# Will this change to a Trainium2 kernel pass its check?

The kernel runs 3 model parts in a row (switch, bloom560, glmedge) on the 8 cores of one Trainium2 chip. It is written with Tile and Bass and kept as a source tree under src/, which a build step joins into one file. The check builds it, runs it in the instruction-level simulator with the race detector on, and compares the outputs with a reference. The source before the change passes.

## The change

~~~diff
--- a/src/bloom/inputs.py
+++ b/src/bloom/inputs.py
@@ -1,13 +1,12 @@
 from src.bloom.config import D, KQ, MASKED, NEW, SPAN, TAIL
 from src.common.kinds import ALU, F32, P, bcast, rows
-from src.common.linear import accumulate
-from src.common.stream import Load, matrix, on_all_partitions
+from src.common.linear import accumulate, evacuate
+from src.common.stream import Load, matrix
 BL_LOADS = [
     Load("bl_wo", "experts", matrix("bloom560_w_o"), 4),
     Load("bl_up", "experts", matrix("bloom560_w_up"), 2),
-    Load("bl_bo", "bl.qkv", on_all_partitions("bloom560_b_o", D), 1),
-    Load("bl_bdown", "bl.qkv", on_all_partitions("bloom560_b_down", D), 1),
-    Load("bl_down", "bl.qkv", matrix("bloom560_w_down"), 4),
+    Load("bl_down", "bl.qkv", matrix("bloom560_w_down"), 4, (0, 12)),
+    Load("bl_down", "bl.proj", matrix("bloom560_w_down"), 4, (12, 16)),
 ]
 def clear_folded(env, b):
     for key, slot in (("tail", "bl_tail"), ("ga", "bl_ga"), ("ba", "bl_ba")):
@@ -27,6 +26,18 @@
         v = b[name]
         load(f"bloom560_{name[0]}_a", 1, v[:, 0, :], v[:, 1, :])
     env.w.group([tail] + [b[n] for n in ("wq", "wk", "wv", "ga", "ba")], dmas)
+def load_rows(env, b):
+    b["rows"] = env.sb("bl_rows")
+    env.w.group([b["rows"]], [(b["rows"][0:1, i, :], rows(env.ins[f"bloom560_b_{name}"], 0, [[D, 1], [1, D]]))
+                              for i, name in enumerate(("o", "down"))])
+def spread_rows(env, b):
+    for i, name in enumerate(("bo", "bdown")):
+        b[name] = env.sb("bl_" + name)
+        for n, on in ((0, "act"), (1, "dve")):
+            part = slice(n * 512, (n + 1) * 512)
+            ps = env.ps("low", [P, 512], F32)
+            accumulate(env, ps[:], [(env.consts.ones[0:1, :], b["rows"][0:1, i, part])])
+            evacuate(env, b[name][:, part], ps[:], on)
 def fold(env, b):
     nc = env.nc
     ps = env.ps("low", [P, 4], F32)
--- a/src/bloom/mlp.py
+++ b/src/bloom/mlp.py
@@ -26,15 +26,15 @@
         env.nc.scalar.copy(out=b["theirs"][theirs, part], in_=bank[theirs, 0:512])
         env.nc.vector.tensor_tensor(out=b["x2"][own, part], in0=bank[own, 0:512], in1=b["x2"][own, part], op=ALU.add)
     return use
-def swap(b, odd, ns):
+def swap(b, odd, n):
     own, theirs = (slice(0, HALF), slice(HALF, P))[::1 if odd else -1]
-    parts = [slice(n * 512, (n + 1) * 512) for n in ns]
-    b["link"].to_peer([(b["from"][own, part], b["theirs"][theirs, part]) for part in parts])
+    part = slice(n * 512, (n + 1) * 512)
+    return b["link"].to_peer(b["from"][own, part], b["theirs"][theirs, part])
 def finish(env, b, odd, n):
     own, part = slice(0, HALF) if odd else slice(HALF, P), slice(n * 512, (n + 1) * 512)
     return env.nc.vector.tensor_tensor(out=b["y1"][own, part], in0=b["x2"][own, part], in1=b["from"][own, part], op=ALU.add)
 def odd_tokens(env, b):
-    b["hid"], b["theirs"], b["turn"] = env.sb("bl_hid"), env.sb("bl_theirs"), 0
+    b["hid"], b["theirs"], b["y1"], b["turn"] = env.sb("bl_hid"), env.sb("bl_theirs"), env.sb("bl_y1"), 0
     env.w.open("bl.hot", env.arrived(b["pair"][:, 1]))
     tiles = iter(range(2 * KH))
     def folds(f, at):
@@ -51,23 +51,28 @@
         folds(f, {9: "dve", 11: "act", 13: "dve", 15: "act"})
     for n in range(2):
         use = sums(env, b, True, n)
-        for on in ("dve", "act", "dve") if n == 0 else ("act", "dve", "act"):
-            fold(env, next(tiles), on)
+        fold(env, next(tiles), "act" if n else "dve")
+        fold(env, next(tiles), "dve" if n else "act")
+        if n:
+            finish(env, b, True, 0)
+        fold(env, next(tiles), "act" if n else "dve")
         use()
+        if n == 0:
+            b["link"].run(swap(b, True, 0))
     assert not [*tiles]
-    swap(b, True, (0, 1))
-def even_tokens(env, b):
-    b["y1"] = env.sb("bl_y1")
+    b["link"].run(swap(b, True, 1), odd_half(env, b, 0))
+def odd_half(env, b, n):
+    part = slice(n * 512, (n + 1) * 512)
+    return b["link"].to_all(env.g["all"][:, part], b["y1"][0:HALF, part], [0, 1])
+def even_tokens(env, b, home):
     for f in range(AHEAD, KF):
         up(env, b, f, of_both(b, False), lambda h: h[:, 2:4, :][:, ::-1, :])
         if f == AHEAD:
-            for n in range(2):
-                finish(env, b, True, n)
+            finish(env, b, True, 1)
     env.nc.scalar.preload_act_table_set(EXP_LN)
-    mine = b["y1"][0:HALF, :]
-    b["odd_home"] = b["link"].from_ranks(env.g["all"][:], mine, [0, 1], b["every"][0:HALF, :, :])
+    b["link"].run(odd_half(env, b, 1), home("odd"))
     return sums(env, b, False, 0)
 def last_sums(env, b):
     sums(env, b, False, 1)()
-    swap(b, False, [1])
+    b["link"].run(swap(b, False, 1))
 
--- a/src/bloom/norm.py
+++ b/src/bloom/norm.py
@@ -35,7 +35,7 @@
 def residual(env, t, b):
     x = b["x"] = env.sb("bl_x")
     for to, n in ((0, 768), (768, 256)):
-        env.nc.gpsimd.tensor_tensor(out=x[:, to:to + n], in0=t["y0"][:, 0:n], in1=env.w["bl_bo"][:, 0, to:to + n], op=ALU.add)
+        env.nc.gpsimd.tensor_tensor(out=x[:, to:to + n], in0=t["y0"][:, 0:n], in1=b["bo"][:, to:to + n], op=ALU.add)
 def second_norm(env, row, x, out):
     gain, bias = env.vec["bloom560_g_m"], env.vec["bloom560_b_m"]
     row.close()
--- a/src/bloom/output.py
+++ b/src/bloom/output.py
@@ -1,18 +1,22 @@
 from src.bloom.mlp import HALF, finish
 from src.common.kinds import P
 from src.common.order import by_place
+def parts(env, b):
+    (odd, _), (even, _) = by_place(env.outs[1], "i r d")
+    return {"odd": (b["every"][0:HALF, :, :], b["y1"][0:HALF, :], odd)} | {
+        n: (b["every"][HALF:P, :, cols], b["y1"][HALF:P, cols], even[:, :, cols])
+        for n, cols in enumerate((slice(0, 512), slice(512, 1024)))}
+def home(env, b, part):
+    every, mine, _ = parts(env, b)[part]
+    return b["link"].home(every, mine)
 def early(env, b):
     finish(env, b, False, 0)
-    b["even_home"] = b["link"].home(b["every"][HALF:P, :, 0:512], b["y1"][HALF:P, 0:512])
+    b["link"].run(home(env, b, 0))
 def store_early(env, b):
-    (odd, _), (even, _) = by_place(env.outs[1], "i r d")
-    b["link"].store([(b["odd_home"], odd), (b["even_home"], even[:, :, 0:512])])
+    b["link"].store([(every, out) for every, _, out in (parts(env, b)[part] for part in ("odd", 0))])
 def last(env, b, g):
     finish(env, b, False, 1)
-    (_, _), (even, _) = by_place(env.outs[1], "i r d")
-    rest = b["every"][HALF:P, :, 512:1024]
-    b["link"].last_home([
-        (g["y"][:, :, :], g["sum"][:], env.outs[2][:, :].rearrange("t (r n) -> t r n", r=8)),
-        (rest, b["y1"][HALF:P, 512:1024], even[:, :, 512:1024])])
+    b["link"].last_home([(g["y"][:, :, :], g["sum"][:], env.outs[2][:, :].rearrange("t (r n) -> t r n", r=8)),
+                         parts(env, b)[1]])
     b["link"].close()
 
--- a/src/bloom/plan.py
+++ b/src/bloom/plan.py
@@ -18,8 +18,9 @@
     Slot("bl_slope", (2,), "sw.qkv", "bl.attn", "f32"),
     Slot("bl_gap_raw", (SPAN,), "sw.qkv", "sw.attn", "i32"),
     Slot("bl_bias", (2, SPAN), "sw.qkv", "bl.attn", "f32"),
-    Slot("bl_bo", (1, D), "bl.qkv", "bl.proj"),
-    Slot("bl_bdown", (1, D), "bl.qkv", "bl.proj"),
+    Slot("bl_rows", (2, D), "sw.proj", "bl.norm", parts=1),
+    Slot("bl_bo", (D,), "bl.norm", "bl.proj"),
+    Slot("bl_bdown", (D,), "bl.norm", "bl.proj"),
     Slot("bl_x", (D,), "bl.qkv", "bl.proj", "f32"),
     Slot("bl_stats", (4, 6), "sw.combine", "bl.proj", "f32"),
     Slot("bl_agg", (2,), "sw.combine", "bl.proj", "f32"),
@@ -36,7 +37,7 @@
     Slot("bl_hid", (KF, 256), "bl.hot", "bl.last"),
     Slot("bl_theirs", (D,), "bl.hot", "gl.out"),
     Slot("bl_from", (D,), "bl.proj", "gl.out"),
-    Slot("bl_y1", (D,), "bl.cold", "gl.out"),
+    Slot("bl_y1", (D,), "bl.hot", "gl.out"),
     Slot("bl_y1_every", (8, D), "bl.proj", "gl.out"),
 ]
 
--- a/src/bloom/project.py
+++ b/src/bloom/project.py
@@ -28,6 +28,6 @@
     keep_warm(env, 4, "wide")
     nc.scalar.preload_act_table(ACT.Gelu_apprx_tanh)
     mine, theirs = (b["pair"][:, who].rearrange("p k t -> p (k t)") for who in range(2))
-    b["link"].to_peer([(theirs, mine)])
-    nc.gpsimd.tensor_tensor(out=x2[:], in0=x2[:], in1=env.w["bl_bdown"][:, 0, :], op=ALU.add)
+    b["link"].run(b["link"].to_peer(theirs, mine))
+    nc.gpsimd.tensor_tensor(out=x2[:], in0=x2[:], in1=b["bdown"][:], op=ALU.add)
 
--- a/src/common/consts.py
+++ b/src/common/consts.py
@@ -14,8 +14,8 @@
         make_identity(nc, self.ident[:])
         self.warm = env.sb("c_warm")
         nc.vector.memset(self.warm[:], 0.0)
-        self.one = env.sb("c_one")
-        nc.vector.memset(self.one[:], 1.0)
+        self.ones = env.sb("c_ones")
+        nc.vector.memset(self.ones[:], 1.0)
     def select(self, name, cols, fill, keep, op, base, step, down):
         env, nc = self.env, self.env.nc
         tile = env.sb(name)
--- a/src/common/exchange.py
+++ b/src/common/exchange.py
@@ -19,39 +19,40 @@
     def __init__(self, env, buffers, count):
         self.env, self.guard = env, directed(env, buffers, count)
         self.cc = self.guard.__enter__()
-        self.sems = list(self.cc.sems)
+        self.sems, self.homes = list(self.cc.sems), {}
     def close(self):
         assert not self.sems
         self.guard.__exit__(None, None, None)
     def take(self, count=1):
         taken, self.sems = self.sems[:count], self.sems[count:]
         return taken
-    def to_peer(self, sends):
-        sems = self.take(len(sends))
+    def run(self, *steps):
         for arm in arms(self.env):
+            for send, _ in steps:
+                send(arm)
+        for _, behind in steps:
+            behind()
+    def to_peer(self, dst, src):
+        (sem,) = self.take()
+        def send(arm):
             peer, mask = peer_of(arm)
-            for sem, (dst, src) in zip(sems, sends):
-                self.cc.remote_dma(dst, src, remote_sem=sem, pid=peer.pnc, routing_id=peer.rid, dma_engine_mask=mask)
-        for sem, (dst, _) in zip(sems, sends):
-            self.cc.wait_inc(sem, 16, acquire=[dst])
-    def from_ranks(self, dst, src, senders, every):
-        recv, home = self.take(2)
+            self.cc.remote_dma(dst, src, remote_sem=sem, pid=peer.pnc, routing_id=peer.rid, dma_engine_mask=mask)
+        return send, lambda: self.cc.wait_inc(sem, 16, acquire=[dst])
+    def to_all(self, dst, src, senders):
+        (sem,) = self.take()
         rows = src.shape[0]
-        for arm in arms(self.env):
+        def send(arm):
             if rank_of(arm) in senders:
                 first = senders.index(rank_of(arm)) * rows
-                self.cc.remote_dma_fused(fan_out(arm, recv, dst[first:first + rows], src))
-            self.to_root(arm, home, every, src)
-        self.cc.wait_inc(recv, len(senders) * FAN_ENGINES, acquire=[dst])
-        return home, every
+                self.cc.remote_dma_fused(fan_out(arm, sem, dst[first:first + rows], src))
+        return send, lambda: self.cc.wait_inc(sem, len(senders) * FAN_ENGINES, acquire=[dst])
+    def home(self, every, mine):
+        (sem,) = self.take()
+        self.homes[every.tensor.name, str(every)] = sem
+        return lambda arm: self.to_root(arm, sem, every, mine), lambda: None
     def all_to_all(self, dst, src, pattern):
         (sem,) = self.take()
         self.cc.wait_inc(sem, self.cc.remote_dma_broadcast_einops(dst, src, remote_sem=sem, rearrange=pattern), acquire=[dst])
-    def home(self, every, mine):
-        (sem,) = self.take()
-        for arm in arms(self.env):
-            self.to_root(arm, sem, every, mine)
-        return sem, every
     def to_root(self, arm, sem, every, mine):
         root, mask = reach(arm, 0)
         self.cc.remote_dma(every[:, rank_of(arm), :], mine, remote_sem=sem, pid=root.pnc, routing_id=root.rid,
@@ -59,7 +60,8 @@
     def store(self, stores):
         for arm in arms(self.env):
             if not rank_of(arm):
-                for (sem, every), out in stores:
+                for every, out in stores:
+                    sem = self.homes[every.tensor.name, str(every)]
                     self.cc.wait_inc(sem, sum(engines_between(r, 0) for r in range(8)), acquire=[every])
                     self.env.nc.gpsimd.dma_start(out=out, in_=every)
     def last_home(self, sends):
--- a/src/common/plan.py
+++ b/src/common/plan.py
@@ -5,7 +5,7 @@
     Slot("c_mirror", (128,), "sw.norm", "sw.attn"),
     Slot("c_natural", (128,), "sw.qkv", "bl.norm"),
     Slot("c_placed", (128,), "sw.qkv", "bl.attn"),
-    Slot("c_one", (1,), "sw.norm", "gl.out"),
+    Slot("c_ones", (128,), "sw.norm", "bl.norm"),
     Slot("c_note", (1,), "sw.norm", "gl.out", bufs=2),
     Slot("c_warm", (512,), "sw.norm", "gl.out"),
     Slot("c_before", (128,), "sw.norm", "sw.combine"),
--- a/src/common/stream.py
+++ b/src/common/stream.py
@@ -1,6 +1,6 @@
 from dataclasses import dataclass
 from typing import Callable
-from src.common.kinds import P, rows
+from src.common.kinds import P
 from src.common.order import after
 RING = 6
 @dataclass
@@ -16,8 +16,6 @@
         w = w[:, :] if tile is None else w[tile, :, :]
         return w.rearrange("(k p) c -> p k c", p=P)
     return source
-def on_all_partitions(name, width):
-    return lambda env: rows(env.ins[name], 0, [[0, P], [width, 1], [1, width]])
 class Stream:
     def __init__(self, env, loads):
         self.env, self.loads, self.tiles, self.turn = env, loads, {}, 0
--- a/src/glm/inputs.py
+++ b/src/glm/inputs.py
@@ -1,7 +1,9 @@
 from src.common.stream import Load, matrix
 GL_LOADS = [
     Load("gl_gate", "bl.qkv", matrix("glmedge_w_gate"), 4),
-    Load("gl_up", "bl.proj", matrix("glmedge_w_up"), 4),
-    Load("gl_down", "bl.hot", matrix("glmedge_w_down"), 2),
+    Load("gl_up", "bl.proj", matrix("glmedge_w_up"), 4, (0, 8)),
+    Load("gl_up", "bl.hot", matrix("glmedge_w_up"), 4, (8, 16)),
+    Load("gl_down", "bl.hot", matrix("glmedge_w_down"), 2, (0, 4)),
+    Load("gl_down", "gl.hidden", matrix("glmedge_w_down"), 2, (4, 6)),
 ]
 
--- a/src/glm/prep.py
+++ b/src/glm/prep.py
@@ -7,7 +7,9 @@
     g["ht"] = [env.sb(f"gl_ht{half}") for half in range(2)]
     for half, on in ((0, "dve"), (1, "act")):
         flipped = transpose_blocks(env, "low" if half else "mid", g["all"][:, half * 512:(half + 1) * 512], 4)
-        evacuate(env, g["ht"][half][:], flipped[:], on)
+        copied = evacuate(env, g["ht"][half][:], flipped[:], on)
+        if half == 0:
+            env.w.open("gl.hidden", copied)
 def scales(env, g):
     sums = env.sb("gl_sums")
     for half, on in ((0, "dve"), (1, "act")):
--- a/src/schedule.py
+++ b/src/schedule.py
@@ -74,6 +74,7 @@
     sw_combine.output(env, t, first, bl_norm.watch_first(env, t))
 def while_tokens_travel(env):
     sw_route.turn_pickers(env, env.t)
+    bl_inputs.load_rows(env, env.b)
     keep_warm(env, 10)
     bl_inputs.fold(env, env.b)
 def bloom(env):
@@ -81,7 +82,8 @@
     env.enter("bl.norm")
     bl_norm.first_norm(env, t, b)
     bl_qkv.share(env, b)
-    keep_warm(env, 22)
+    bl_inputs.spread_rows(env, b)
+    keep_warm(env, 18)
     env.enter("bl.qkv")
     rest_of_v = bl_qkv.project(env, b)
     bl_norm.residual(env, t, b)
@@ -97,13 +99,13 @@
     env.enter("bl.hot")
     bl_mlp.odd_tokens(env, b)
     env.enter("bl.cold")
-    b["use"] = bl_mlp.even_tokens(env, b)
+    b["use"] = bl_mlp.even_tokens(env, b, lambda part: bl_output.home(env, b, part))
 def glm(env):
     b, g = env.b, env.g
     env.enter("gl.hidden")
     gl_prep.turn(env, g)
     b["use"]()
-    bl_mlp.swap(b, False, [0])
+    b["link"].run(bl_mlp.swap(b, False, 0))
     gl_prep.scales(env, g)
     env.t["store_y0"]()
     bl_output.early(env, b)
~~~

## Review

The change rewrites the remote exchange helper, tile lifetimes and load stages. Which order of phases does the schedule run?

~~~text
$ cat -n src/schedule.py | sed -n '1,80p'
1	from src.bloom import attend as bl_attend
2	from src.bloom import inputs as bl_inputs
3	from src.bloom import mlp as bl_mlp
4	from src.bloom import norm as bl_norm
5	from src.bloom import output as bl_output
6	from src.bloom import project as bl_project
7	from src.bloom import qkv as bl_qkv
8	from src.bloom.plan import BL_SLOTS
9	from src.common.env import Env
10	from src.common.linear import keep_warm
11	from src.common.plan import COMMON_SLOTS, attention_slots
12	from src.common.vectors import LATE
13	from src.glm import down as gl_down
14	from src.glm import hidden as gl_hidden
15	from src.glm import inputs as gl_inputs
16	from src.glm import output as gl_output
17	from src.glm import prep as gl_prep
18	from src.glm.plan import GL_SLOTS
19	from src.switch import attend as sw_attend
20	from src.switch import combine as sw_combine
21	from src.switch import experts as sw_experts
22	from src.switch import inputs as sw_inputs
23	from src.switch import project as sw_project
24	from src.switch import qkv as sw_qkv
25	from src.switch import route as sw_route
26	from src.switch.plan import SW_SLOTS
27	ORDER = ["sw.norm", "sw.qkv", "sw.attn", "sw.proj", "sw.combine", "bl.norm", "bl.qkv", "bl.attn", "bl.proj", "bl.hot",
28	         "bl.cold", "gl.hidden", "gl.down", "bl.last", "gl.out"]
29	def run(tc, ins, outs):
30	    slots = COMMON_SLOTS + SW_SLOTS + BL_SLOTS + GL_SLOTS + attention_slots("sw") + attention_slots("bl")
31	    env = Env(tc, ins, outs, slots, ORDER, sw_inputs.SW_LOADS + bl_inputs.BL_LOADS + gl_inputs.GL_LOADS)
32	    with tc.manual_schedule():
33	        switch(env)
34	        bloom(env)
35	        glm(env)
36	    env.close()
37	def switch(env):
38	    t, b = env.t, env.b
39	    env.enter("sw.norm")
40	    sw_inputs.load_tokens(env, t)
41	    sw_inputs.load_attention(env, t)
42	    env.find_core()
43	    env.consts.first()
44	    sw_inputs.load_tables(env, t)
45	    sw_inputs.load_own(env, t)
46	    late = env.vec.load(LATE, "v_late_rows")
47	    env.w.open("start")
48	    sw_qkv.norm(env, t)
49	    sw_qkv.gained_weights(env, t)
50	    env.consts.rest()
51	    sw_attend.prepare(env, t)
52	    bl_inputs.clear_folded(env, b)
53	    bl_inputs.load_folded(env, b)
54	    env.enter("sw.qkv")
55	    sw_qkv.project(env, t)
56	    env.consts.orders()
57	    bl_inputs.alibi(env, b)
58	    env.enter("sw.attn")
59	    t["v"] = env.sb("sw_v")
60	    sw_attend.attend(env, t, sw_qkv.values(env, t))
61	    sw_attend.swap(env, t)
62	    env.enter("sw.proj")
63	    env.vec.turn(LATE, late, "v_late")
64	    keep_warm(env, 3, "wide")
65	    sw_route.busiest(env, t)
66	    sw_route.setup(env, t)
67	    keep_warm(env, 5)
68	    sw_project.project_out(env, t)
69	    first = sw_experts.one_round(env, t, meanwhile=lambda: while_tokens_travel(env))
70	    env.enter("sw.combine")
71	    sw_combine.more_rounds(env, t)
72	    bl_qkv.open_share(env, b)
73	    keep_warm(env, 13, "wide")
74	    sw_combine.output(env, t, first, bl_norm.watch_first(env, t))
75	def while_tokens_travel(env):
76	    sw_route.turn_pickers(env, env.t)
77	    keep_warm(env, 10)
78	    bl_inputs.fold(env, env.b)
79	def bloom(env):
80	    t, b = env.t, env.b
~~~

The order is ORDER at lines 27 and 28, with gl.hidden after bl.cold and bl.last after gl.down; while_tokens_travel is handed to sw_experts.one_round at line 69. What do the remaining lines of src/schedule.py call in bloom and glm?

~~~text
$ cat -n src/schedule.py | sed -n '79,140p'
79	def bloom(env):
80	    t, b = env.t, env.b
81	    env.enter("bl.norm")
82	    bl_norm.first_norm(env, t, b)
83	    bl_qkv.share(env, b)
84	    keep_warm(env, 22)
85	    env.enter("bl.qkv")
86	    rest_of_v = bl_qkv.project(env, b)
87	    bl_norm.residual(env, t, b)
88	    sw_combine.publish(env, t)
89	    env.enter("bl.attn")
90	    bl_attend.attend(env, b, rest_of_v)
91	    bl_attend.swap(env, b)
92	    keep_warm(env, 12)
93	    env.enter("bl.proj")
94	    gl_output.clear(env, env.g)
95	    bl_project.open_link(env, b, env.g)
96	    bl_project.project_out(env, b)
97	    env.enter("bl.hot")
98	    bl_mlp.odd_tokens(env, b)
99	    env.enter("bl.cold")
100	    b["use"] = bl_mlp.even_tokens(env, b)
101	def glm(env):
102	    b, g = env.b, env.g
103	    env.enter("gl.hidden")
104	    gl_prep.turn(env, g)
105	    b["use"]()
106	    bl_mlp.swap(b, False, [0])
107	    gl_prep.scales(env, g)
108	    env.t["store_y0"]()
109	    bl_output.early(env, b)
110	    gl_hidden.hidden(env, g)
111	    env.enter("gl.down")
112	    bl_output.store_early(env, b)
113	    gl_down.down(env, g)
114	    gl_output.spread(env, b, g)
115	    env.enter("bl.last")
116	    bl_mlp.last_sums(env, b)
117	    env.enter("gl.out")
118	    gl_output.total(env, g)
119	    bl_output.last(env, b, g)
~~~

How do the load stream classes in src/common/stream.py treat a Load with a stage, a count and a range?

~~~text
$ cat -n src/common/stream.py | sed -n '1,80p'
1	from dataclasses import dataclass
2	from typing import Callable
3	from src.common.kinds import P, rows
4	from src.common.order import after
5	RING = 6
6	@dataclass
7	class Load:
8	    slot: str
9	    window: str
10	    source: Callable
11	    step: int
12	    part: tuple = (0, None)
13	def matrix(name, tile=None):
14	    def source(env):
15	        w = env.ins[name]
16	        w = w[:, :] if tile is None else w[tile, :, :]
17	        return w.rearrange("(k p) c -> p k c", p=P)
18	    return source
19	def on_all_partitions(name, width):
20	    return lambda env: rows(env.ins[name], 0, [[0, P], [width, 1], [1, width]])
21	class Stream:
22	    def __init__(self, env, loads):
23	        self.env, self.loads, self.tiles, self.turn = env, loads, {}, 0
24	        self.sems = [env.tc.alloc_semaphore(f"stream{i}") for i in range(RING)]
25	    def group(self, tiles, dmas, behind=None):
26	        sem = self.sems[self.turn % RING]
27	        self.turn += 1
28	        with self.env.tc.tile_critical(name="loads", done={(sem, 16 * len(dmas)): tiles}) as section:
29	            for dst, src in dmas:
30	                self.env.nc.sync.dma_start(out=dst, in_=src).then_inc(sem, 16)
31	        if behind is not None:
32	            after(self.env, section, behind)
33	    def open(self, window, behind=None):
34	        for load in self.loads:
35	            if load.window == window:
36	                src = load.source(self.env)
37	                if load.slot not in self.tiles:
38	                    self.tiles[load.slot] = self.env.sb(load.slot)
39	                dst, (first, last) = self.tiles[load.slot], load.part
40	                steps = [slice(k, k + load.step) for k in range(first, last or src.shape[1], load.step)]
41	                self.group([dst], [(dst[:, k, :], src[:, k, :]) for k in steps], behind)
42	    def __getitem__(self, slot):
43	        return self.tiles[slot]
~~~

Stream.group in src/common/stream.py lines 25 to 32 takes one of six semaphores in turn and calls after() for the optional instruction behind; open() at lines 33 to 41 issues each Load whose window matches. The hazards are semaphores reused in the ring and tile lifetimes. What do the moved finish and swap calls in src/bloom/mlp.py read and write?

~~~text
$ cat -n src/bloom/mlp.py | sed -n '1,75p'
1	from src.bloom.config import KD, KF
2	from src.common.consts import EXP_LN
3	from src.common.kinds import ACT, ALU, F32, P
4	from src.common.linear import accumulate
5	from src.glm.config import KH
6	from src.glm.fold import fold
7	AHEAD = 8
8	HALF = P // 2
9	def up(env, b, f, tokens, blocks):
10	    b["turn"] += 1
11	    bank = env.ps("low" if b["turn"] % 2 else "mid", [P, 2, HALF], F32)
12	    accumulate(env, bank[:], ((env.w["bl_up"][:, k, f * P:(f + 1) * P], tokens(k)) for k in range(KD)))
13	    env.nc.scalar.activation(out=blocks(b["hid"][:, f, :].rearrange("p (a t) -> p a t", t=HALF)), in_=bank[:],
14	                             func=ACT.Gelu_apprx_tanh, bias=env.vec["bloom560_b_up"][:, f:f + 1])
15	def of(b, who):
16	    return lambda k: b["pair"][:, who, k, :].rearrange("p (a t) -> p a t", t=HALF)
17	def of_both(b, odd):
18	    part = slice(0, HALF) if odd else slice(HALF, P)
19	    return lambda k: b["pair"][:, :, k, part]
20	def sums(env, b, odd, n):
21	    part, cols = slice(n * 512, (n + 1) * 512), slice(0, P) if odd else slice(P, 2 * P)
22	    bank = env.ps("wide", [P, 1024], F32)
23	    accumulate(env, bank[:, 0:512], ((b["hid"][:, f, cols], env.w["bl_down"][:, f, part]) for f in range(KF)))
24	    def use():
25	        own, theirs = (slice(0, HALF), slice(HALF, P))[::1 if odd else -1]
26	        env.nc.scalar.copy(out=b["theirs"][theirs, part], in_=bank[theirs, 0:512])
27	        env.nc.vector.tensor_tensor(out=b["x2"][own, part], in0=bank[own, 0:512], in1=b["x2"][own, part], op=ALU.add)
28	    return use
29	def swap(b, odd, ns):
30	    own, theirs = (slice(0, HALF), slice(HALF, P))[::1 if odd else -1]
31	    parts = [slice(n * 512, (n + 1) * 512) for n in ns]
32	    b["link"].to_peer([(b["from"][own, part], b["theirs"][theirs, part]) for part in parts])
33	def finish(env, b, odd, n):
34	    own, part = slice(0, HALF) if odd else slice(HALF, P), slice(n * 512, (n + 1) * 512)
35	    return env.nc.vector.tensor_tensor(out=b["y1"][own, part], in0=b["x2"][own, part], in1=b["from"][own, part], op=ALU.add)
36	def odd_tokens(env, b):
37	    b["hid"], b["theirs"], b["turn"] = env.sb("bl_hid"), env.sb("bl_theirs"), 0
38	    env.w.open("bl.hot", env.arrived(b["pair"][:, 1]))
39	    tiles = iter(range(2 * KH))
40	    def folds(f, at):
41	        if f in at:
42	            fold(env, next(tiles), at[f])
43	    for f in range(AHEAD):
44	        up(env, b, f, of(b, 0), lambda h: h[:, 0::3, :])
45	        folds(f, {0: "dve", 3: "dve", 6: "dve"})
46	    for f in range(AHEAD):
47	        up(env, b, f, of(b, 1), lambda h: h[:, 1:3, :])
48	        folds(f, {1: "act", 4: "dve", 6: "act"})
49	    for f in range(AHEAD, KF):
50	        up(env, b, f, of_both(b, True), lambda h: h[:, 0:2, :])
51	        folds(f, {9: "dve", 11: "act", 13: "dve", 15: "act"})
52	    for n in range(2):
53	        use = sums(env, b, True, n)
54	        for on in ("dve", "act", "dve") if n == 0 else ("act", "dve", "act"):
55	            fold(env, next(tiles), on)
56	        use()
57	    assert not [*tiles]
58	    swap(b, True, (0, 1))
59	def even_tokens(env, b):
60	    b["y1"] = env.sb("bl_y1")
61	    for f in range(AHEAD, KF):
62	        up(env, b, f, of_both(b, False), lambda h: h[:, 2:4, :][:, ::-1, :])
63	        if f == AHEAD:
64	            for n in range(2):
65	                finish(env, b, True, n)
66	    env.nc.scalar.preload_act_table_set(EXP_LN)
67	    mine = b["y1"][0:HALF, :]
68	    b["odd_home"] = b["link"].from_ranks(env.g["all"][:], mine, [0, 1], b["every"][0:HALF, :, :])
69	    return sums(env, b, False, 0)
70	def last_sums(env, b):
71	    sums(env, b, False, 1)()
72	    swap(b, False, [1])
~~~

finish reads the b["x2"] and b["from"] halves at lines 33 to 35. One more link semaphore is taken, since odd_half runs twice. How many does open_link in src/bloom/project.py request, and which buffers does it guard?

~~~text
$ cat -n src/bloom/project.py | sed -n '1,40p'
1	from src.bloom.config import D
2	from src.bloom.norm import RowStats, second_norm
3	from src.common.exchange import Link
4	from src.common.kinds import ACT, ALU
5	from src.common.linear import accumulate, halves, keep_warm
6	def open_link(env, b, g):
7	    b["pair"], b["from"], b["every"] = env.sb("bl_pair"), env.sb("bl_from"), env.sb("bl_y1_every")
8	    env.nc.gpsimd.memset(b["every"][64:128, :, 512:1024], 0.0)
9	    b["link"] = Link(env, [b["pair"][:, 1].rearrange("p k t -> p (k t)"), b["from"][:], g["all"][:], g["parts"][:, :, :],
10	                           b["every"][:, :, :], g["y"][:, :, :]], 11)
11	def project_out(env, b):
12	    nc = env.nc
13	    x2, row = env.sb("bl_x2"), RowStats(env)
14	    def product(ps, n):
15	        first, _ = accumulate(env, ps[:], (
16	            (b["mix_in"][:, c, :], env.w["bl_wo"][:, c, n * 512:(n + 1) * 512]) for c in range(8)))
17	        if n == 0:
18	            env.w.open("bl.proj", first)
19	    def residual(ps, n):
20	        part = slice(n * 512, (n + 1) * 512)
21	        nc.vector.tensor_tensor(out=x2[:, part], in0=ps[:], in1=b["x"][:, part], op=ALU.add)
22	        for at in (0, 256):
23	            row.take(x2[:, n * 512 + at:n * 512 + at + 256])
24	    halves(env, D, product, residual)
25	    b["x2"] = x2
26	    keep_warm(env, 10, "wide")
27	    second_norm(env, row, x2, b["pair"][:, 0])
28	    keep_warm(env, 4, "wide")
29	    nc.scalar.preload_act_table(ACT.Gelu_apprx_tanh)
30	    mine, theirs = (b["pair"][:, who].rearrange("p k t -> p (k t)") for who in range(2))
31	    b["link"].to_peer([(theirs, mine)])
32	    nc.gpsimd.tensor_tensor(out=x2[:], in0=x2[:], in1=env.w["bl_bdown"][:, 0, :], op=ALU.add)
~~~

open_link at src/bloom/project.py lines 9 and 10 asks for 11 semaphores and guards pair, from, all, parts, every and y. How does src/common/exchange.py take, wait and close, and does last_home or all_to_all take more?

~~~text
$ cat -n src/common/exchange.py | sed -n '1,80p'
1	from concourse.bass import Dst, RemoteDMATransfer, Src
2	from src.common.kinds import GROUPS
3	from src.common.routes import CROSSING, ENGINE_PAIRS, FAN_ENGINES, arms, engines_between, peer_of, rank_of, reach
4	class Broadcasts:
5	    def __init__(self, env, buffers, stream=None):
6	        self.guard = env.tc.collective(replica_groups=GROUPS, shared_outs=buffers, sems=len(buffers), stream=stream)
7	        self.buffers, self.cc = buffers, self.guard.__enter__()
8	    def send(self, sources, kind, pattern):
9	        counts = [self.cc.remote_dma_broadcast_einops(dst, src, remote_sem=sem, **{kind: pattern})
10	                  for sem, dst, src in zip(self.cc.sems, self.buffers, sources)]
11	        for sem, inc, dst in zip(self.cc.sems, counts, self.buffers):
12	            self.cc.wait_inc(sem, inc, acquire=[dst])
13	        self.guard.__exit__(None, None, None)
14	def all_to_all(env, dst, src, pattern):
15	    Broadcasts(env, [dst]).send([src], "rearrange", pattern)
16	def directed(env, shared, sems=1):
17	    return env.tc.collective(replica_groups=GROUPS, shared_outs=shared, sems=sems, alternate_barrier_sems=True)
18	class Link:
19	    def __init__(self, env, buffers, count):
20	        self.env, self.guard = env, directed(env, buffers, count)
21	        self.cc = self.guard.__enter__()
22	        self.sems = list(self.cc.sems)
23	    def close(self):
24	        assert not self.sems
25	        self.guard.__exit__(None, None, None)
26	    def take(self, count=1):
27	        taken, self.sems = self.sems[:count], self.sems[count:]
28	        return taken
29	    def to_peer(self, sends):
30	        sems = self.take(len(sends))
31	        for arm in arms(self.env):
32	            peer, mask = peer_of(arm)
33	            for sem, (dst, src) in zip(sems, sends):
34	                self.cc.remote_dma(dst, src, remote_sem=sem, pid=peer.pnc, routing_id=peer.rid, dma_engine_mask=mask)
35	        for sem, (dst, _) in zip(sems, sends):
36	            self.cc.wait_inc(sem, 16, acquire=[dst])
37	    def from_ranks(self, dst, src, senders, every):
38	        recv, home = self.take(2)
39	        rows = src.shape[0]
40	        for arm in arms(self.env):
41	            if rank_of(arm) in senders:
42	                first = senders.index(rank_of(arm)) * rows
43	                self.cc.remote_dma_fused(fan_out(arm, recv, dst[first:first + rows], src))
44	            self.to_root(arm, home, every, src)
45	        self.cc.wait_inc(recv, len(senders) * FAN_ENGINES, acquire=[dst])
46	        return home, every
47	    def all_to_all(self, dst, src, pattern):
48	        (sem,) = self.take()
49	        self.cc.wait_inc(sem, self.cc.remote_dma_broadcast_einops(dst, src, remote_sem=sem, rearrange=pattern), acquire=[dst])
50	    def home(self, every, mine):
51	        (sem,) = self.take()
52	        for arm in arms(self.env):
53	            self.to_root(arm, sem, every, mine)
54	        return sem, every
55	    def to_root(self, arm, sem, every, mine):
56	        root, mask = reach(arm, 0)
57	        self.cc.remote_dma(every[:, rank_of(arm), :], mine, remote_sem=sem, pid=root.pnc, routing_id=root.rid,
58	                           dma_engine_mask=mask)
59	    def store(self, stores):
60	        for arm in arms(self.env):
61	            if not rank_of(arm):
62	                for (sem, every), out in stores:
63	                    self.cc.wait_inc(sem, sum(engines_between(r, 0) for r in range(8)), acquire=[every])
64	                    self.env.nc.gpsimd.dma_start(out=out, in_=every)
65	    def last_home(self, sends):
66	        sems = self.take(len(sends))
67	        for arm in arms(self.env):
68	            for sem, (every, mine, _) in zip(sems, sends):
69	                self.to_root(arm, sem, every, mine)
70	            if not rank_of(arm):
71	                for sem, (every, _, _) in zip(sems, sends):
72	                    self.cc.wait_inc(sem, sum(engines_between(r, 0) for r in range(8)), acquire=[every])
73	        for queue, (every, _, out) in zip((self.env.nc.sync, self.env.nc.scalar), sends):
74	            queue.dma_start(out=out, in_=every)
75	def fan_out(arm, recv, slot, src):
76	    near, far = ([pair for pair in ENGINE_PAIRS if bool(pair & CROSSING) == crosses] for crosses in (False, True))
77	    sends = []
78	    for to in range(8):
79	        core, _ = reach(arm, to)
80	        mask = (near if to // 4 == rank_of(arm) // 4 else far).pop()
~~~

exchange.py line 27 slices self.sems without checking, and last_home zips at lines 66 to 74, so a short list could drop a send silently. The changed count must be worked out. Which lines in src use the link, take semaphores, or touch consts.one and b["every"]?

~~~text
$ grep -rnE '"link"\]|\.take\(|consts\.one|\.all_to_all\(|"every"|c_one|"odd_home"|"even_home"|from_ranks|to_peer|directed\(' src
src/bloom/norm.py:22:        t["row"].take(t["y0"][:, n * 384:(n + 1) * 384])
src/bloom/norm.py:24:            t["row"].take(t["y0"][:, 0:256])
src/bloom/output.py:6:    b["even_home"] = b["link"].home(b["every"][HALF:P, :, 0:512], b["y1"][HALF:P, 0:512])
src/bloom/output.py:9:    b["link"].store([(b["odd_home"], odd), (b["even_home"], even[:, :, 0:512])])
src/bloom/output.py:13:    rest = b["every"][HALF:P, :, 512:1024]
src/bloom/output.py:14:    b["link"].last_home([
src/bloom/output.py:17:    b["link"].close()
src/bloom/mlp.py:32:    b["link"].to_peer([(b["from"][own, part], b["theirs"][theirs, part]) for part in parts])
src/bloom/mlp.py:68:    b["odd_home"] = b["link"].from_ranks(env.g["all"][:], mine, [0, 1], b["every"][0:HALF, :, :])
src/bloom/project.py:7:    b["pair"], b["from"], b["every"] = env.sb("bl_pair"), env.sb("bl_from"), env.sb("bl_y1_every")
src/bloom/project.py:8:    env.nc.gpsimd.memset(b["every"][64:128, :, 512:1024], 0.0)
src/bloom/project.py:9:    b["link"] = Link(env, [b["pair"][:, 1].rearrange("p k t -> p (k t)"), b["from"][:], g["all"][:], g["parts"][:, :, :],
src/bloom/project.py:10:                           b["every"][:, :, :], g["y"][:, :, :]], 11)
src/bloom/project.py:23:            row.take(x2[:, n * 512 + at:n * 512 + at + 256])
src/bloom/project.py:31:    b["link"].to_peer([(theirs, mine)])
src/common/consts.py:17:        self.one = env.sb("c_one")
src/common/plan.py:8:    Slot("c_one", (1,), "sw.norm", "gl.out"),
src/common/exchange.py:16:def directed(env, shared, sems=1):
src/common/exchange.py:20:        self.env, self.guard = env, directed(env, buffers, count)
src/common/exchange.py:29:    def to_peer(self, sends):
src/common/exchange.py:30:        sems = self.take(len(sends))
src/common/exchange.py:37:    def from_ranks(self, dst, src, senders, every):
src/common/exchange.py:38:        recv, home = self.take(2)
src/common/exchange.py:48:        (sem,) = self.take()
src/common/exchange.py:51:        (sem,) = self.take()
src/common/exchange.py:66:        sems = self.take(len(sends))
src/common/exchange.py:85:    with directed(env, [every[:, :, :]]) as cc:
src/glm/output.py:9:    b["link"].all_to_all(g["parts"][:], g["part"][:], "R p (S n) -> S p R n")
~~~

The printed lines show the callers: one to_peer, three swaps, from_ranks, home, all_to_all in src/glm/output.py line 9, and last_home. The old need is 11; the new one, with two odd_half steps and home, reaches 12. consts.one has no user besides consts.py line 17 in the printed patterns. Another hazard is memory: the new bl_rows, the earlier start of bl_bo and bl_bdown (bl.norm) and of bl_y1 (bl.hot), and c_ones, which is larger than c_one but ends at bl.norm instead of gl.out. Where does the placement code read a Slot's first and last phase?

~~~text
$ grep -rnE 'Slot\b|def sb|def ps|def enter|\.first|\.last\b|SBUF|LIMIT|parts=|budget|place' src/common
src/common/arena.py:5:SBUF_BYTES = 212_863 // 32 * 32
src/common/arena.py:10:class Slot:
src/common/arena.py:21:def place(slots, order):
src/common/arena.py:23:    spans = {s.name: (at[s.first], at[s.last]) for s in slots}
src/common/arena.py:25:    placed, offsets = [], {}
src/common/arena.py:28:        taken = sorted((o, o + n) for o, n, c, d in placed if c <= b and a <= d)
src/common/arena.py:34:        assert off + s.bytes * s.bufs <= SBUF_BYTES, f"{s.name}: {off} + {s.bytes * s.bufs} bytes do not fit"
src/common/arena.py:35:        placed.append((off, s.bytes * s.bufs, a, b))
src/common/arena.py:41:        self.offsets = place(slots, order)
src/common/arena.py:46:    def enter(self, stage):
src/common/arena.py:49:    def sbuf(self, name):
src/common/arena.py:52:        live = self.order[self.order.index(s.first):self.order.index(s.last) + 1]
src/common/arena.py:58:    def psum(self, name, shape, dtype):
src/common/pipe.py:25:        for place, (engine, step) in enumerate(steps):
src/common/pipe.py:28:            mark = self.raise_count((kind, place, engine), step(*args))
src/common/pipe.py:30:    def sum_behind(self, bank, pairs, engine, place, before):
src/common/pipe.py:34:                env.nc.tensor.wait_ge(env.pipe_sem(("step", place, engine, self.set)), before + i + 1)
src/common/order.py:4:def by_place(out, dims):
src/common/consts.py:36:        self.placed = self.one_hot("c_placed", [(0, P // 2, -1, -2, 1), (P // 2, P, 0, -2, 1)])
src/common/plan.py:1:from src.common.arena import Slot
src/common/plan.py:4:    Slot("c_ident", (128,), "sw.norm", "gl.out"),
src/common/plan.py:5:    Slot("c_mirror", (128,), "sw.norm", "sw.attn"),
src/common/plan.py:6:    Slot("c_natural", (128,), "sw.qkv", "bl.norm"),
src/common/plan.py:7:    Slot("c_placed", (128,), "sw.qkv", "bl.attn"),
src/common/plan.py:8:    Slot("c_one", (1,), "sw.norm", "gl.out"),
src/common/plan.py:9:    Slot("c_note", (1,), "sw.norm", "gl.out", bufs=2),
src/common/plan.py:10:    Slot("c_warm", (512,), "sw.norm", "gl.out"),
src/common/plan.py:11:    Slot("c_before", (128,), "sw.norm", "sw.combine"),
src/common/plan.py:12:    Slot("c_block", (128,), "sw.norm", "sw.combine"),
src/common/plan.py:13:    Slot("c_raw", (128,), "sw.norm", "sw.attn", "i32"),
src/common/plan.py:14:    Slot("c_count", (128,), "sw.norm", "sw.combine", "f32"),
src/common/plan.py:15:    Slot("c_eps0", (1,), "sw.norm", "gl.hidden", "f32"),
src/common/plan.py:16:    Slot("c_eps1", (1,), "sw.norm", "bl.proj", "f32"),
src/common/plan.py:17:    Slot("v_late_rows", (128,), "sw.norm", "sw.proj"),
src/common/plan.py:18:    Slot("v_late", (count(LATE),), "sw.proj", "bl.cold", "f32"),
src/common/plan.py:23:        Slot(f"{layer}_at_s", (1024,), stage, stage, "f32", bufs=3),
src/common/plan.py:24:        Slot(f"{layer}_at_p", (1024,), stage, stage, bufs=3),
src/common/plan.py:25:        Slot(f"{layer}_at_pt", (8, 128), stage, stage, bufs=3),
src/common/plan.py:26:        Slot(f"{layer}_at_top", (1,), stage, stage, "f32", bufs=4),
src/common/plan.py:27:        Slot(f"{layer}_at_sum", (2,), stage, stage, "f32", bufs=4),
(49 lines in all)
~~~

The grep shows that placement lives in src/common/arena.py lines 5 to 58 and asserts the size at line 34. How does it choose an offset, refuse a size, and check the stage in sbuf?

~~~text
$ cat -n src/common/arena.py | sed -n '1,72p'
1	from dataclasses import dataclass
2	from math import prod
3	from concourse import mybir
4	from src.common.kinds import BF16, F32, P
5	SBUF_BYTES = 212_863 // 32 * 32
6	SIZE = {"bf16": 2, "f32": 4, "i32": 4}
7	BANKS = {"wide": (0, 2, 2), "mid": (4, 1, 2), "low": (6, 1, 2)}
8	BANK_BYTES = 2048
9	@dataclass
10	class Slot:
11	    name: str
12	    shape: tuple
13	    first: str
14	    last: str
15	    dtype: str = "bf16"
16	    bufs: int = 1
17	    parts: int = P
18	    @property
19	    def bytes(self):
20	        return -(-prod(self.shape) * SIZE[self.dtype] // 32) * 32
21	def place(slots, order):
22	    at = {stage: i for i, stage in enumerate(order)}
23	    spans = {s.name: (at[s.first], at[s.last]) for s in slots}
24	    assert len(spans) == len(slots), "two slots have one name"
25	    placed, offsets = [], {}
26	    for s in sorted(slots, key=lambda s: (spans[s.name][0] - spans[s.name][1], -s.bytes * s.bufs)):
27	        a, b = spans[s.name]
28	        taken = sorted((o, o + n) for o, n, c, d in placed if c <= b and a <= d)
29	        off = 0
30	        for lo, hi in taken:
31	            if off + s.bytes * s.bufs <= lo:
32	                break
33	            off = max(off, hi)
34	        assert off + s.bytes * s.bufs <= SBUF_BYTES, f"{s.name}: {off} + {s.bytes * s.bufs} bytes do not fit"
35	        placed.append((off, s.bytes * s.bufs, a, b))
36	        offsets[s.name] = off
37	    return offsets
38	class Arena:
39	    def __init__(self, env, slots, order):
40	        self.slots = {s.name: s for s in slots}
41	        self.offsets = place(slots, order)
42	        self.types = {"bf16": BF16, "f32": F32, "i32": mybir.dt.int32}
43	        self.pool = env.stack.enter_context(env.tc.tile_pool(name="arena", bufs=1))
44	        self.banks = env.stack.enter_context(env.tc.psum_pool(name="banks", bufs=1))
45	        self.order, self.now, self.count = list(order), 0, 0
46	    def enter(self, stage):
47	        self.now += 1
48	        assert self.order[self.now - 1] == stage, f"stage {stage} is out of order"
49	    def sbuf(self, name):
50	        s = self.slots[name]
51	        now = self.order[self.now - 1]
52	        live = self.order[self.order.index(s.first):self.order.index(s.last) + 1]
53	        assert now in live, f"{name} lives in {live}, not in {now}"
54	        self.count += 1
55	        return self.pool.tile(
56	            [s.parts, *s.shape], self.types[s.dtype], name=f"{name}_{self.count}", tag=name, bufs=s.bufs,
57	            offset=self.offsets[name])
58	    def psum(self, name, shape, dtype):
59	        first, banks, bufs = BANKS[name]
60	        self.count += 1
61	        assert prod(shape[1:]) * (4 if dtype == F32 else 2) <= banks * BANK_BYTES
62	        return self.banks.tile(
63	            shape, dtype, name=f"{name}_{self.count}", tag=name, bufs=bufs, offset=first * BANK_BYTES,
64	            padded_shape=[P, banks * BANK_BYTES // (4 if dtype == F32 else 2)] if len(shape) == 2 else None)
~~~

arena.py lines 21 to 37 place by lifetime then size, refusing what exceeds SBUF_BYTES, and line 53 checks the stage at allocation. The stream ring of six semaphores gains groups. What do the pages in docs say of tile_critical with done?

~~~text
$ grep -rnE 'done=|`done`' docs
(library or docs, not printed)
~~~

The docs grep pointed to docs/trainium-docs/programming-models/02-tile.md lines 140 to 160. How do sections with done share one semaphore, and is the reuse ordered?

~~~text
$ cat -n docs/trainium-docs/programming-models/02-tile.md | sed -n '138,166p'
(library or docs, not printed)
~~~

Line 157 of 02-tile.md says of a semaphore listed under done= that its increments are held back until the section before has completed its count; stream.py lists its ring semaphores in this way. The link takes 12 semaphores against 11 in open_link. Still open are the PSUM order, the full placement and the text of the homes key. Does the check fail on the dropped last send of y1?

## Verdict

1. The change splits the odd send in two, moves both bias rows to PE broadcasts, and splits loads.
2. The link semaphores are the heaviest risk. Before: to_peer 1, odd swaps 2, from_ranks 2, even swap 1, home 1, all_to_all 1, last swap 1, last_home 2, total 11, as project.py line 10 asks. After: to_peer 1, odd swaps 2, odd_half 2, home odd 1, even swap 1, home 0 1, all_to_all 1, last swap 1, last_home 2, total 12, while line 10 is unchanged.
3. exchange.py line 27 slices without a check, so last_home at line 66 gets one semaphore. zip at lines 68 and 71 drops the second entry, parts(env, b)[1], and line 24 still passes. Neither its send nor its wait is issued.
4. Line 73 zips queues with sends, so the block is stored anyway. project.py line 8 set every[64:128, :, 512:1024] to zero, so the read is of written memory and the even tokens' columns 512 to 1023 come out as zero.
5. Ring semaphores: by 02-tile.md line 157, increments of a semaphore listed under done= are held back until the section before has completed its count. Stages: arena.py line 53 admits each new sb. c_one has no reader in the grep.
6. Open: the full placement below 212832 bytes was not worked out, nor the PSUM order in spread_rows, nor the text of the homes key; each weighs less than step 3.

Forecast: wrong values.

## The check

~~~text
tile_stack_switch_bloom560_glmedge.py: 43 modules, 1704 lines
Relative error of output 0 in the simulator: 3.939e-03
Relative error of output 1 in the simulator: 4.995e-01
Relative error of output 2 in the simulator: 7.617e-03
E   AssertionError: relative error 4.994728e-01 > 2e-2 in output 1
E   assert 0.4994728455025107 < 0.02
1 failed
~~~

## Finding the cause

The run gave relative error 0.4995 in output 1 and small errors in outputs 0 and 2, which agrees with a quarter of output 1 being lost. Do the lines of the changed exchange.py still take slots by an unchecked slice and pair sends by zip?

~~~text
$ cat -n src/common/exchange.py | sed -n '18,78p'
18	class Link:
19	    def __init__(self, env, buffers, count):
20	        self.env, self.guard = env, directed(env, buffers, count)
21	        self.cc = self.guard.__enter__()
22	        self.sems, self.homes = list(self.cc.sems), {}
23	    def close(self):
24	        assert not self.sems
25	        self.guard.__exit__(None, None, None)
26	    def take(self, count=1):
27	        taken, self.sems = self.sems[:count], self.sems[count:]
28	        return taken
29	    def run(self, *steps):
30	        for arm in arms(self.env):
31	            for send, _ in steps:
32	                send(arm)
33	        for _, behind in steps:
34	            behind()
35	    def to_peer(self, dst, src):
36	        (sem,) = self.take()
37	        def send(arm):
38	            peer, mask = peer_of(arm)
39	            self.cc.remote_dma(dst, src, remote_sem=sem, pid=peer.pnc, routing_id=peer.rid, dma_engine_mask=mask)
40	        return send, lambda: self.cc.wait_inc(sem, 16, acquire=[dst])
41	    def to_all(self, dst, src, senders):
42	        (sem,) = self.take()
43	        rows = src.shape[0]
44	        def send(arm):
45	            if rank_of(arm) in senders:
46	                first = senders.index(rank_of(arm)) * rows
47	                self.cc.remote_dma_fused(fan_out(arm, sem, dst[first:first + rows], src))
48	        return send, lambda: self.cc.wait_inc(sem, len(senders) * FAN_ENGINES, acquire=[dst])
49	    def home(self, every, mine):
50	        (sem,) = self.take()
51	        self.homes[every.tensor.name, str(every)] = sem
52	        return lambda arm: self.to_root(arm, sem, every, mine), lambda: None
53	    def all_to_all(self, dst, src, pattern):
54	        (sem,) = self.take()
55	        self.cc.wait_inc(sem, self.cc.remote_dma_broadcast_einops(dst, src, remote_sem=sem, rearrange=pattern), acquire=[dst])
56	    def to_root(self, arm, sem, every, mine):
57	        root, mask = reach(arm, 0)
58	        self.cc.remote_dma(every[:, rank_of(arm), :], mine, remote_sem=sem, pid=root.pnc, routing_id=root.rid,
59	                           dma_engine_mask=mask)
60	    def store(self, stores):
61	        for arm in arms(self.env):
62	            if not rank_of(arm):
63	                for every, out in stores:
64	                    sem = self.homes[every.tensor.name, str(every)]
65	                    self.cc.wait_inc(sem, sum(engines_between(r, 0) for r in range(8)), acquire=[every])
66	                    self.env.nc.gpsimd.dma_start(out=out, in_=every)
67	    def last_home(self, sends):
68	        sems = self.take(len(sends))
69	        for arm in arms(self.env):
70	            for sem, (every, mine, _) in zip(sems, sends):
71	                self.to_root(arm, sem, every, mine)
72	            if not rank_of(arm):
73	                for sem, (every, _, _) in zip(sems, sends):
74	                    self.cc.wait_inc(sem, sum(engines_between(r, 0) for r in range(8)), acquire=[every])
75	        for queue, (every, _, out) in zip((self.env.nc.sync, self.env.nc.scalar), sends):
76	            queue.dma_start(out=out, in_=every)
77	def fan_out(arm, recv, slot, src):
78	    near, far = ([pair for pair in ENGINE_PAIRS if bool(pair & CROSSING) == crosses] for crosses in (False, True))
~~~

The changed exchange.py keeps the unchecked slice at line 27 and the zips at lines 70 and 73. Which lines of the library give the limit NUM_COLLECTIVE_SEM_LANES and how the ring grows?

~~~text
$ grep -rnE 'NUM_COLLECTIVE_SEM_LANES|collective_sem_count' lib/concourse
(library or docs, not printed)
~~~

Which lines of the changed source now call the steps of the link, and does the list agree with twelve slots taken?

~~~text
$ grep -rnE '"link"\]|swap\(b|odd_half\(|home\(|\], 11\)' src
src/bloom/output.py:9:def home(env, b, part):
src/bloom/output.py:11:    return b["link"].home(every, mine)
src/bloom/output.py:14:    b["link"].run(home(env, b, 0))
src/bloom/output.py:16:    b["link"].store([(every, out) for every, _, out in (parts(env, b)[part] for part in ("odd", 0))])
src/bloom/output.py:19:    b["link"].last_home([(g["y"][:, :, :], g["sum"][:], env.outs[2][:, :].rearrange("t (r n) -> t r n", r=8)),
src/bloom/output.py:21:    b["link"].close()
src/bloom/mlp.py:29:def swap(b, odd, n):
src/bloom/mlp.py:32:    return b["link"].to_peer(b["from"][own, part], b["theirs"][theirs, part])
src/bloom/mlp.py:61:            b["link"].run(swap(b, True, 0))
src/bloom/mlp.py:63:    b["link"].run(swap(b, True, 1), odd_half(env, b, 0))
src/bloom/mlp.py:64:def odd_half(env, b, n):
src/bloom/mlp.py:66:    return b["link"].to_all(env.g["all"][:, part], b["y1"][0:HALF, part], [0, 1])
src/bloom/mlp.py:73:    b["link"].run(odd_half(env, b, 1), home("odd"))
src/bloom/mlp.py:77:    b["link"].run(swap(b, False, 1))
src/bloom/project.py:9:    b["link"] = Link(env, [b["pair"][:, 1].rearrange("p k t -> p (k t)"), b["from"][:], g["all"][:], g["parts"][:, :, :],
src/bloom/project.py:10:                           b["every"][:, :, :], g["y"][:, :, :]], 11)
src/bloom/project.py:31:    b["link"].run(b["link"].to_peer(theirs, mine))
src/schedule.py:102:    b["use"] = bl_mlp.even_tokens(env, b, lambda part: bl_output.home(env, b, part))
src/schedule.py:108:    b["link"].run(bl_mlp.swap(b, False, 0))
src/common/exchange.py:49:    def home(self, every, mine):
src/common/exchange.py:67:    def last_home(self, sends):
src/glm/output.py:9:    b["link"].all_to_all(g["parts"][:], g["part"][:], "R p (S n) -> S p R n")
~~~

The call list agrees with twelve slots against the 11 at src/bloom/project.py line 10, and the unchecked slice stands at exchange.py line 27. The lane grep pointed to lib/concourse/tile.py lines 1492 to 1495 and 2038 to 2042. Do the lines near 1490 allow a request of twelve?

~~~text
$ cat -n lib/concourse/tile.py | sed -n '1488,1524p'
(library or docs, not printed)
~~~

Which lines of check.log name the failing output, a stopped worker or a semaphore limit?

~~~text
$ grep -rnE 'Relative|Error|sem|lane|Race|worker' check.log
5:INFO: forking 8 workers one after another
14:INFO: coresim phase fork 8 workers: 0.72s wall, 0.70s cpu in this process
16:INFO: coresim phase workers simulate: 12.57s wall, 0.06s cpu in this process
17:INFO: coresim workers (min-max): CoreSim init 0.99-1.69s, waited at start gate 0.00-0.00s, simulated 10.88-12.34s
28:E   AssertionError: relative error 4.994728e-01 > 2e-2 in output 1
35:INFO     concourse.worker_tree:worker_tree.py:479 forking 8 workers one after another
36:INFO     concourse:_compat.py:1108 coresim phase fork 8 workers: 0.72s wall, 0.70s cpu in this process
38:INFO     concourse:_compat.py:1108 coresim phase workers simulate: 12.57s wall, 0.06s cpu in this process
39:INFO     concourse:_compat.py:1108 coresim workers (min-max): CoreSim init 0.99-1.69s, waited at start gate 0.00-0.00s, simulated 10.88-12.34s
~~~

tile.py lines 1492 to 1495 describe a count of semaphores per context, 8 by default, that grows to the count of a larger request, with NUM_COLLECTIVE_SEM_LANES as its cap; the value of that cap was not printed. check.log names output 1 and no stopped worker. Does a request of twelve semaphores in src/bloom/project.py line 10 bring output 1 within 2e-2?

The check names output 1 with relative error 0.4995, near the square root of one quarter, as when a quarter of the values is zero. The change splits the odd fan-out in src/bloom/mlp.py lines 63 and 73 into two to_all steps, each taking a semaphore, while src/bloom/project.py line 10 still asks for 11. Before last_home ten are taken: to_peer 1, odd swaps 2, odd_half 2, home odd 1, even swap 1, home 0 1, all_to_all 1, last swap 1. At src/common/exchange.py line 68 take(2) returns one, and zip at lines 70 and 73 drops the send and wait of parts(env, b)[1]. Lines 75 and 76 still store that block, which project.py line 8 had set to zero: even tokens, columns 512 to 1023.

~~~diff
--- a/src/bloom/project.py
+++ b/src/bloom/project.py
@@ -7,7 +7,7 @@
     b["pair"], b["from"], b["every"] = env.sb("bl_pair"), env.sb("bl_from"), env.sb("bl_y1_every")
     env.nc.gpsimd.memset(b["every"][64:128, :, 512:1024], 0.0)
     b["link"] = Link(env, [b["pair"][:, 1].rearrange("p k t -> p (k t)"), b["from"][:], g["all"][:], g["parts"][:, :, :],
-                           b["every"][:, :, :], g["y"][:, :, :]], 11)
+                           b["every"][:, :, :], g["y"][:, :, :]], 12)
 def project_out(env, b):
     nc = env.nc
     x2, row = env.sb("bl_x2"), RowStats(env)
~~~

With twelve semaphores last_home sends both blocks and rank 0 waits for both, so output 1 likely falls to an error of the size of the other two outputs, below 2e-2, and the check likely passes. The remaining risk is the upper limit of semaphores in the pool, whose value was not printed.

~~~text
tile_stack_switch_bloom560_glmedge.py: 43 modules, 1704 lines
Relative error of output 0 in the simulator: 3.939e-03
Relative error of output 1 in the simulator: 6.661e-03
Relative error of output 2 in the simulator: 7.617e-03
1 passed
~~~

## Why

The change sends rows 0 to 63 of bl_y1 in two to_all steps, each taking its own semaphore, so the Link in src/common/exchange.py needs twelve, while src/bloom/project.py line 10 still asked for 11. Link.take slices its list without a length check, so last_home, the last taker, got one semaphore for two sends. Its zips then dropped the send and the wait for bl_y1_every[64:128, :, 512:1024], yet the scalar queue stored that block, zeroed at project.py line 8; the assert in close found an empty list. Output 1 showed error 0.4995; changing 11 to 12 alone brought 6.661e-03 and a pass. In these versions the check passed where the count asked for equalled the count needed (11 before the change, 12 after the fix) and failed where 11 met a need of 12.

Read before the verdict: src/schedule.py:1-80, src/schedule.py:79-140, src/common/stream.py:1-80, src/bloom/mlp.py:1-75, src/bloom/project.py:1-40, src/common/exchange.py:1-80, src/common/arena.py:1-72, docs/trainium-docs/programming-models/02-tile.md:138-166.
